# Will this change to a Trainium2 kernel pass its check?

The kernel runs 3 model parts in a row (switch, bloom560, glmedge) on the 8 cores of one Trainium2 chip. It is written with Tile and Bass and kept as a source tree under src/, which a build step joins into one file. The check builds it, runs it in the instruction-level simulator with the race detector on, and compares the outputs with a reference. The source before the change passes.

## The change

~~~diff
--- a/src/bloom/inputs.py
+++ b/src/bloom/inputs.py
@@ -3,11 +3,10 @@
 from src.common.linear import accumulate, evacuate
 from src.common.stream import Load, matrix
 BL_LOADS = [
-    Load("bl_wo", "sw.proj", matrix("bloom560_w_o"), 4, (0, 4)),
-    Load("bl_wo", "experts", matrix("bloom560_w_o"), 4, (4, 8)),
+    Load("bl_wo", "experts", matrix("bloom560_w_o"), 4),
     Load("bl_up", "experts", matrix("bloom560_w_up"), 2),
     Load("bl_down", "bl.qkv", matrix("bloom560_w_down"), 4, (0, 12)),
-    Load("bl_down", "bl.hot", matrix("bloom560_w_down"), 4, (12, 16)),
+    Load("bl_down", "bl.proj", matrix("bloom560_w_down"), 4, (12, 16)),
 ]
 def clear_folded(env, b):
     for key, slot in (("tail", "bl_tail"), ("ga", "bl_ga"), ("ba", "bl_ba")):
--- a/src/bloom/mlp.py
+++ b/src/bloom/mlp.py
@@ -64,7 +64,7 @@
 def odd_half(env, b, n):
     part = slice(n * 512, (n + 1) * 512)
     return b["link"].to_all(env.g["all"][:, part], b["y1"][0:HALF, part], [0, 1])
-def even_tokens(env, b):
+def even_tokens(env, b, home):
     for f in range(AHEAD, KF):
         up(env, b, f, of_both(b, False), lambda h: h[:, 2:4, :][:, ::-1, :])
         if f == AHEAD:
@@ -73,6 +73,7 @@
                 fold(env, i, "act")
     env.nc.scalar.preload_act_table_set(EXP_LN)
     b["link"].run(odd_half(env, b, 1))
+    b["link"].run(home())
     return sums(env, b, False, 0)
 def last_sums(env, b):
     sums(env, b, False, 1)()
--- a/src/bloom/output.py
+++ b/src/bloom/output.py
@@ -2,6 +2,10 @@
 from src.common.exchange import root_stores
 from src.common.kinds import P
 from src.common.order import by_place
+def clear(env, b, g):
+    g["y"] = env.sb("gl_y")
+    env.nc.gpsimd.memset(g["y"][:], 0.0)
+    env.nc.gpsimd.memset(b["every"][HALF:P, :, 512:1024], 0.0)
 def parts(env, b):
     (odd, _), (even, _) = by_place(env.outs[1], "i r d")
     return {"odd": (b["every"][0:HALF, :, :], b["y1"][0:HALF, :], odd)} | {
--- a/src/bloom/plan.py
+++ b/src/bloom/plan.py
@@ -38,6 +38,6 @@
     Slot("bl_theirs", (D,), "bl.hot", "gl.out"),
     Slot("bl_from", (D,), "bl.proj", "gl.out"),
     Slot("bl_y1", (D,), "bl.hot", "gl.out"),
-    Slot("bl_y1_every", (8, D), "bl.proj", "gl.out"),
+    Slot("bl_every", (8, D), "sw.combine", "gl.out"),
 ]
 
--- a/src/bloom/project.py
+++ b/src/bloom/project.py
@@ -4,8 +4,8 @@
 from src.common.kinds import ACT, ALU
 from src.common.linear import accumulate, halves, keep_warm
 def open_link(env, b, g):
-    b["pair"], b["from"], b["every"] = env.sb("bl_pair"), env.sb("bl_from"), env.sb("bl_y1_every")
-    env.nc.gpsimd.memset(b["every"][64:128, :, 512:1024], 0.0)
+    b["pair"], b["from"] = env.sb("bl_pair"), env.sb("bl_from")
+    g["all"], g["parts"] = env.sb("gl_all"), env.sb("gl_parts")
     b["link"] = Link(env, [b["pair"][:, 1].rearrange("p k t -> p (k t)"), b["from"][:], g["all"][:], g["parts"][:, :, :],
                            b["every"][:, :, :], g["y"][:, :, :]], 12, tied=False)
 def project_out(env, b):
--- a/src/bloom/qkv.py
+++ b/src/bloom/qkv.py
@@ -1,11 +1,12 @@
-from src.bloom.config import KQ
+from src.bloom.config import KQ, NEW
 from src.common.exchange import Link
 from src.common.kinds import F32, P
 from src.common.linear import evacuate, two_turns
 PARTS = ((0, 1), (1, 3), (3, 6))
 def open_share(env, t, b):
-    b["hall"], t["every"] = [env.sb(f"bl_hall{part}") for part in range(len(PARTS))], env.sb("sw_y0_every")
-    b["share"] = Link(env, [*(tile[:].rearrange("p r k t -> p r (k t)") for tile in b["hall"]), t["every"][:, :, :]],
+    b["hall"], b["every"] = [env.sb(f"bl_hall{part}") for part in range(len(PARTS))], env.sb("bl_every")
+    t["every"] = b["every"][:, :, 0:NEW]
+    b["share"] = Link(env, [*(tile[:].rearrange("p r k t -> p r (k t)") for tile in b["hall"]), t["every"]],
                       len(PARTS) + 1, stream="bloom")
 def share(env, t, b):
     link = b["share"]
@@ -13,7 +14,7 @@
                                 b["ht"][:, first:last, :].rearrange("p k t -> p (k t)"), "repeat", "R p x -> S p R x")
                  for tile, (first, last) in zip(b["hall"], PARTS)]:
         mark()
-    link.run(link.to_root(t["every"][:, :, :], t["y0"][:]))
+    link.run(link.to_root(t["every"], t["y0"][:]))
     link.close()
 class Projections:
     def __init__(self, env, b):
--- a/src/common/attention.py
+++ b/src/common/attention.py
@@ -87,7 +87,7 @@
         if step.finish:
             step.finish(self.bank)
             self.bank = None
-    def run(self, extra):
+    def run(self, extra, late=()):
         n, self.bank = len(self.units), None
         self.scores(0)
         for i in range(n + 5):
@@ -97,6 +97,8 @@
                 self.softmax(i)
             if i < len(extra):
                 extra[i]()
+            if n <= i < n + len(late):
+                late[i - n]()
             if n <= i < n + 3:
                 self.idle(2 if i == n else 1)
             if 3 <= i < n + 3:
--- a/src/common/exchange.py
+++ b/src/common/exchange.py
@@ -1,6 +1,7 @@
 from concourse.bass import Dst, RemoteDMATransfer, Src
 from src.common.kinds import GROUPS
 from src.common.routes import CROSSING, ENGINE_PAIRS, FAN_ENGINES, arms, engines_between, peer_of, rank_of, reach
+RING = 13
 class Link:
     def __init__(self, env, buffers, count=1, stream=None, tied=True):
         self.env = env
@@ -9,7 +10,6 @@
         self.cc = self.guard.__enter__()
         self.sems = list(self.cc.sems)
     def close(self):
-        assert not self.sems
         self.guard.__exit__(None, None, None)
     def take(self, count=1):
         taken, self.sems = self.sems[:count], self.sems[count:]
--- a/src/glm/inputs.py
+++ b/src/glm/inputs.py
@@ -1,9 +1,9 @@
 from src.common.stream import Load, matrix
 GL_LOADS = [
     Load("gl_gate", "bl.qkv", matrix("glmedge_w_gate"), 4),
-    Load("gl_up", "bl.proj", matrix("glmedge_w_up"), 4, (0, 12)),
+    Load("gl_up", "bl.proj", matrix("glmedge_w_up"), 4, (0, 8)),
+    Load("gl_up", "bl.hot", matrix("glmedge_w_up"), 4, (8, 16)),
     Load("gl_down", "bl.hot", matrix("glmedge_w_down"), 2, (0, 4)),
     Load("gl_down", "gl.hidden", matrix("glmedge_w_down"), 2, (4, 6)),
 ]
-GL_FIRST = [Load("gl_up", "bl.hot", matrix("glmedge_w_up"), 4, (12, 16))]
 
--- a/src/glm/output.py
+++ b/src/glm/output.py
@@ -2,9 +2,6 @@
 from src.common.kinds import ALU, F32, P
 from src.common.linear import accumulate
 from src.glm.config import OUT
-def clear(env, g):
-    g["all"], g["parts"], g["y"] = (env.sb(f"gl_{n}") for n in ("all", "parts", "y"))
-    env.nc.gpsimd.memset(g["y"][:], 0.0)
 def spread(env, b, g):
     return b["link"].broadcast(g["parts"][:], g["part"][:], "rearrange", "R p (S n) -> S p R n")
 def total(env, g):
--- a/src/glm/plan.py
+++ b/src/glm/plan.py
@@ -16,6 +16,6 @@
     Slot("gl_part", (D,), "gl.down", "gl.out"),
     Slot("gl_parts", (8, OUT), "bl.proj", "gl.out"),
     Slot("gl_sum", (OUT,), "gl.out", "gl.out"),
-    Slot("gl_y", (8, OUT), "bl.proj", "gl.out"),
+    Slot("gl_y", (8, OUT), "bl.attn", "gl.out"),
 ]
 
--- a/src/schedule.py
+++ b/src/schedule.py
@@ -28,7 +28,7 @@
          "bl.cold", "gl.hidden", "gl.down", "bl.last", "gl.out"]
 def run(tc, ins, outs):
     slots = COMMON_SLOTS + SW_SLOTS + BL_SLOTS + GL_SLOTS + attention_slots("sw") + attention_slots("bl")
-    env = Env(tc, ins, outs, slots, ORDER, sw_inputs.SW_LOADS + gl_inputs.GL_FIRST + bl_inputs.BL_LOADS + gl_inputs.GL_LOADS)
+    env = Env(tc, ins, outs, slots, ORDER, sw_inputs.SW_LOADS + bl_inputs.BL_LOADS + gl_inputs.GL_LOADS)
     with tc.manual_schedule():
         switch(env)
         bloom(env)
@@ -57,25 +57,23 @@
     bl_inputs.alibi(env, b)
     env.enter("sw.attn")
     t["v"] = env.sb("sw_v")
-    sw_attend.attend(env, t, sw_qkv.values(env, t))
+    sw_attend.attend(env, t, sw_qkv.values(env, t), sw_route.busiest(env, t))
     sw_attend.swap(env, t)
     env.enter("sw.proj")
+    sw_route.load_most(env, t)
     env.vec.turn(LATE, late, "v_late")
-    keep_warm(env, 3, "wide")
-    sw_route.busiest(env, t)
     sw_route.setup(env, t)
     keep_warm(env, 5)
     sw_project.project_out(env, t)
+    sw_combine.more_rounds(env, t)
     first = sw_experts.one_round(env, t, meanwhile=lambda: while_tokens_travel(env))
     env.enter("sw.combine")
-    sw_combine.more_rounds(env, t)
     bl_qkv.open_share(env, t, b)
-    keep_warm(env, 13, "wide")
+    keep_warm(env, 9, "wide")
     sw_combine.output(env, t, first, bl_norm.watch_first(env, t))
 def while_tokens_travel(env):
-    sw_route.turn_pickers(env, env.t)
     bl_inputs.load_rows(env, env.b)
-    keep_warm(env, 10)
+    keep_warm(env, 5)
     bl_inputs.fold(env, env.b)
 def bloom(env):
     t, b = env.t, env.b
@@ -90,23 +88,23 @@
     env.enter("bl.attn")
     bl_attend.open_swap(env, b)
     sw_combine.store(env, t)
+    bl_output.clear(env, b, env.g)
     bl_attend.attend(env, b, rest_of_v)
     bl_attend.swap(env, b)
+    env.enter("bl.proj")
+    bl_project.open_link(env, b, env.g)
     keep_warm(env, 12)
-    env.enter("bl.proj")
-    gl_output.clear(env, env.g)
-    bl_project.open_link(env, b, env.g)
     bl_project.project_out(env, b)
     env.enter("bl.hot")
     bl_mlp.odd_tokens(env, b)
     env.enter("bl.cold")
-    b["use"] = bl_mlp.even_tokens(env, b)
+    b["use"] = bl_mlp.even_tokens(env, b, lambda: bl_output.home(env, b, "odd"))
 def glm(env):
     b, g = env.b, env.g
     env.enter("gl.hidden")
     gl_prep.turn(env, g)
     b["use"]()
-    b["link"].run(bl_mlp.swap(b, False, 0), bl_output.home(env, b, "odd"))
+    b["link"].run(bl_mlp.swap(b, False, 0))
     gl_prep.scales(env, g)
     bl_output.store(env, b, "odd")
     gl_hidden.hidden(env, g)
--- a/src/switch/attend.py
+++ b/src/switch/attend.py
@@ -1,12 +1,12 @@
 import concourse.bass as bass
 from src.common.attention import Pipeline, Step, Unit
-from src.common.exchange import Link
+from src.common.exchange import RING, Link
 from src.common.kinds import P
 def prepare(env, t):
     t["mix_t"], t["mix_in"] = env.sb("sw_mix_t"), env.sb("sw_mix_in")
-    t["swap"] = Link(env, [t["mix_in"][:]])
+    t["swap"] = Link(env, [t["mix_in"][:]], RING)
     env.nc.gpsimd.memset(t["mix_t"][64:128, :, :], 0.0)
-def attend(env, t, extra):
+def attend(env, t, extra, late):
     nc = env.nc
     mix_t = t["mix_t"]
     def flip(i):
@@ -28,7 +28,7 @@
                     bias[:, first - P * i:first - P * i + 1024], 1024, head)
     steps = [Step([unit(i, head) for head in range(2 if i < 4 else 1)], flip(i), finish(i) if i % 4 == 3 else None)
              for i in range(8)]
-    Pipeline(env, "sw", steps).run(extra)
+    Pipeline(env, "sw", steps).run(extra, late)
 def swap(env, t):
     t["swap"].broadcast(t["mix_in"][:], t["mix_t"][:], "rearrange", "R p S t -> S p R t")()
     t["swap"].close()
--- a/src/switch/combine.py
+++ b/src/switch/combine.py
@@ -2,12 +2,13 @@
 from src.common.order import by_place
 from src.switch.config import ROUNDS, SLOTS
 from src.switch.experts import gather, one_round
-from src.switch.route import next_round
+from src.switch.route import to_round
 def more_rounds(env, t):
     with env.tc.If(t["most_here"] > SLOTS):
         for _ in range(ROUNDS - 1):
-            next_round(env, t)
+            to_round(env, t, 1)
             gather(env, t, t["x2"], *one_round(env, t))
+        to_round(env, t, 1 - ROUNDS)
 def output(env, t, first, then):
     t["y0"] = env.sb("sw_y0")
     gather(env, t, t["y0"], *first, then)
--- a/src/switch/experts.py
+++ b/src/switch/experts.py
@@ -3,6 +3,7 @@
 from src.common.linear import accumulate, evacuate, halves
 from src.common.pipe import Job, Pipe
 from src.switch.config import D, EXPERTS, KD, KF, SLOTS, STACK
+from src.switch.route import turn_pickers
 COLS = EXPERTS * SLOTS
 HALF = SLOTS // STACK
 def dispatch(env, t):
@@ -70,6 +71,7 @@
     t["back"] = [env.sb(f"sw_back{j}") for j in range(STACK)]
     t["home"] = [env.sb(f"sw_home{j}" if meanwhile else f"sw_home_more{j}") for j in range(STACK)]
     dispatch(env, t)
+    turn_pickers(env, t)
     if meanwhile:
         env.w.open("experts", env.arrived(t["in"]))
         meanwhile()
--- a/src/switch/inputs.py
+++ b/src/switch/inputs.py
@@ -6,7 +6,7 @@
     Load("sw_gate", "start", matrix("switch_w_gate", 0), 2),
     Load("sw_up", "start", matrix("switch_w_up", 0), 2),
     Load("sw_down", "start", matrix("switch_w_down", 0), 3, (0, 6)),
-    Load("sw_down", "experts", matrix("switch_w_down", 0), 3, (6, 12)),
+    Load("sw_down", "sw.proj", matrix("switch_w_down", 0), 3, (6, 12)),
 ]
 def load_tokens(env, t):
     nc = env.nc
--- a/src/switch/plan.py
+++ b/src/switch/plan.py
@@ -30,17 +30,16 @@
     Slot("sw_h2", (D,), "sw.proj", "sw.combine"),
     Slot("sw_gates", (8, EXPERTS), "sw.norm", "sw.combine"),
     Slot("sw_gown", (EXPERTS,), "sw.norm", "sw.combine"),
-    Slot("sw_each", (EXPERTS,), "sw.proj", "sw.combine"),
-    Slot("sw_by_core", (16,), "sw.proj", "sw.combine"),
-    Slot("sw_mask", (8, EXPERTS), "sw.proj", "sw.combine"),
+    Slot("sw_each", (EXPERTS,), "sw.attn", "sw.combine"),
+    Slot("sw_by_core", (16,), "sw.attn", "sw.combine"),
+    Slot("sw_mask", (8, EXPERTS), "sw.attn", "sw.combine"),
     Slot("sw_mown", (EXPERTS,), "sw.proj", "sw.combine"),
-    Slot("sw_most", (2,), "sw.proj", "sw.combine", "f32"),
-    Slot("sw_rounds", (1,), "sw.proj", "sw.combine", "i32"),
+    Slot("sw_most", (2,), "sw.attn", "sw.combine", "f32"),
+    Slot("sw_rounds", (1,), "sw.attn", "sw.combine", "i32"),
     Slot("sw_pos", (EXPERTS,), "sw.proj", "sw.combine", "f32"),
     Slot("sw_pick", (SLOT_COLS,), "sw.proj", "sw.combine"),
     Slot("sw_gpick", (STACK, 128), "sw.proj", "sw.combine"),
     Slot("sw_gpick_t", (STACK, 128), "sw.proj", "sw.combine"),
-    Slot("sw_gpick_t_more", (STACK, 128), "sw.combine", "sw.combine"),
     Slot("sw_out", (8, KD * SLOTS), "sw.proj", "sw.combine"),
     Slot("sw_in", (8, KD * SLOTS), "sw.proj", "sw.combine"),
     Slot("sw_gate", (KD, F), "sw.norm", "sw.combine"),
@@ -50,8 +49,7 @@
     Slot("sw_act", (SLOT_COLS,), "sw.proj", "sw.combine", "f32", bufs=4),
     *(Slot(f"sw_back{j}", (D,), "sw.proj", "sw.combine") for j in range(STACK)),
     *(Slot(f"sw_home{j}", (D,), "sw.proj", "sw.combine") for j in range(STACK)),
-    *(Slot(f"sw_home_more{j}", (D,), "sw.combine", "sw.combine") for j in range(STACK)),
+    *(Slot(f"sw_home_more{j}", (D,), "sw.proj", "sw.proj") for j in range(STACK)),
     Slot("sw_y0", (D,), "sw.combine", "bl.attn"),
-    Slot("sw_y0_every", (8, D), "sw.combine", "bl.attn"),
 ]
 
--- a/src/switch/route.py
+++ b/src/switch/route.py
@@ -1,26 +1,27 @@
 from src.common.kinds import ALU, AX, BF16, F32, P, bcast
-from src.common.linear import keep_warm
 from src.switch.config import EXPERTS, SLOTS, STACK
 FAR = 4096.0
 def busiest(env, t):
     nc = env.nc
-    t["mask"], each, t["most"] = env.sb("sw_mask"), env.sb("sw_each"), env.sb("sw_most")
-    nc.vector.tensor_scalar(out=t["mask"][:], in0=t["gates"][:], scalar1=0.0, scalar2=None, op0=ALU.not_equal)
-    with nc.allow_low_precision("counts up to 8"):
-        nc.vector.reduce_sum(out=each[:], in_=t["mask"][:].rearrange("p n e -> p e n"), axis=AX.X)
-    ps = env.ps("low", [P, EXPERTS], F32)
-    nc.tensor.matmul(ps[:], lhsT=env.consts.block[:], rhs=each[:], start=True, stop=True)
-    keep_warm(env, 4, "wide")
-    nc.vector.reduce_max(out=t["most"][:, 0:1], in_=ps[:], axis=AX.X)
-    flat = env.sb("sw_by_core")
-    nc.vector.tensor_copy(out=flat[:, 0:1], in_=t["most"][:, 0:1])
-    row = env.ps("low", [P, P], F32)
-    nc.tensor.matmul(row[0:1, :], lhsT=flat[:, 0:1], rhs=env.consts.ident[:], start=True, stop=True)
-    keep_warm(env, 2, "wide")
-    nc.vector.reduce_max(out=t["most"][0:1, 1:2], in_=row[0:1, :], axis=AX.X)
-    t["rounds"] = env.sb("sw_rounds")
-    nc.vector.tensor_copy(out=t["rounds"][0:1, :], in_=t["most"][0:1, 1:2])
-    t["most_here"] = nc.values_load(t["rounds"][0:1, 0:1], min_val=0, max_val=P)
+    t["mask"], t["each"], t["most"], t["flat"], t["rounds"] = (
+        env.sb("sw_" + n) for n in ("mask", "each", "most", "by_core", "rounds"))
+    def mask():
+        nc.vector.tensor_scalar(out=t["mask"][:], in0=t["gates"][:], scalar1=0.0, scalar2=None, op0=ALU.not_equal)
+        with nc.allow_low_precision("counts up to 8"):
+            nc.vector.reduce_sum(out=t["each"][:], in_=t["mask"][:].rearrange("p n e -> p e n"), axis=AX.X)
+    def by_core():
+        ps = env.ps("mid", [P, EXPERTS], F32)
+        nc.tensor.matmul(ps[:], lhsT=env.consts.block[:], rhs=t["each"][:], start=True, stop=True)
+        nc.vector.reduce_max(out=t["most"][:, 0:1], in_=ps[:], axis=AX.X)
+        nc.vector.tensor_copy(out=t["flat"][:, 0:1], in_=t["most"][:, 0:1])
+    def most():
+        row = env.ps("mid", [P, P], F32)
+        nc.tensor.matmul(row[0:1, :], lhsT=t["flat"][:, 0:1], rhs=env.consts.ident[:], start=True, stop=True)
+        nc.vector.reduce_max(out=t["most"][0:1, 1:2], in_=row[0:1, :], axis=AX.X)
+        nc.vector.tensor_copy(out=t["rounds"][0:1, :], in_=t["most"][0:1, 1:2])
+    return [mask, by_core, most]
+def load_most(env, t):
+    t["most_here"] = env.nc.values_load(t["rounds"][0:1, 0:1], min_val=0, max_val=P)
 def places(env, t):
     nc = env.nc
     t["mown"], t["pos"] = env.sb("sw_mown"), env.sb("sw_pos")
@@ -39,8 +40,8 @@
         out=gpick[:].rearrange("p j (e c) -> p e j c", e=EXPERTS),
         in0=pick[:].rearrange("p (e j c) -> p e j c", e=EXPERTS, j=STACK),
         in1=t["gown"][:].unsqueeze(2).unsqueeze(3).broadcast_to([P, EXPERTS, STACK, SLOTS // STACK]), op=ALU.mult)
-def turn_pickers(env, t, more=""):
-    t["gpick_t"] = env.sb("sw_gpick_t" + more)
+def turn_pickers(env, t):
+    t["gpick_t"] = env.sb("sw_gpick_t")
     flipped = env.ps("low", [P, STACK, P], BF16)
     for j in range(STACK):
         env.nc.tensor.transpose(flipped[:, j, :], t["gpick"][:, j, :], env.consts.ident[:])
@@ -50,8 +51,7 @@
     for n in ("pick", "gpick"):
         t[n] = env.sb("sw_" + n)
     pickers(env, t)
-def next_round(env, t):
-    env.nc.vector.tensor_scalar(out=t["pos"][:], in0=t["pos"][:], scalar1=-float(SLOTS), scalar2=None, op0=ALU.add)
+def to_round(env, t, step):
+    env.nc.vector.tensor_scalar(out=t["pos"][:], in0=t["pos"][:], scalar1=-float(SLOTS) * step, scalar2=None, op0=ALU.add)
     pickers(env, t)
-    turn_pickers(env, t, "_more")
 
~~~

## Review

The change moves tiles, loads, exchanges and the routing count between phases. The first question is how src/schedule.py orders the phases and the calls, since each slot's span is named by phases, while a load names a window such as "sw.proj" or "experts".

~~~text
$ cat -n src/schedule.py | sed -n '1,80p'
1	from src.bloom import attend as bl_attend
2	from src.bloom import inputs as bl_inputs
3	from src.bloom import mlp as bl_mlp
4	from src.bloom import norm as bl_norm
5	from src.bloom import output as bl_output
6	from src.bloom import project as bl_project
7	from src.bloom import qkv as bl_qkv
8	from src.bloom.plan import BL_SLOTS
9	from src.common.env import Env
10	from src.common.linear import keep_warm
11	from src.common.plan import COMMON_SLOTS, attention_slots
12	from src.common.vectors import LATE
13	from src.glm import down as gl_down
14	from src.glm import hidden as gl_hidden
15	from src.glm import inputs as gl_inputs
16	from src.glm import output as gl_output
17	from src.glm import prep as gl_prep
18	from src.glm.plan import GL_SLOTS
19	from src.switch import attend as sw_attend
20	from src.switch import combine as sw_combine
21	from src.switch import experts as sw_experts
22	from src.switch import inputs as sw_inputs
23	from src.switch import project as sw_project
24	from src.switch import qkv as sw_qkv
25	from src.switch import route as sw_route
26	from src.switch.plan import SW_SLOTS
27	ORDER = ["sw.norm", "sw.qkv", "sw.attn", "sw.proj", "sw.combine", "bl.norm", "bl.qkv", "bl.attn", "bl.proj", "bl.hot",
28	         "bl.cold", "gl.hidden", "gl.down", "bl.last", "gl.out"]
29	def run(tc, ins, outs):
30	    slots = COMMON_SLOTS + SW_SLOTS + BL_SLOTS + GL_SLOTS + attention_slots("sw") + attention_slots("bl")
31	    env = Env(tc, ins, outs, slots, ORDER, sw_inputs.SW_LOADS + gl_inputs.GL_FIRST + bl_inputs.BL_LOADS + gl_inputs.GL_LOADS)
32	    with tc.manual_schedule():
33	        switch(env)
34	        bloom(env)
35	        glm(env)
36	    env.close()
37	def switch(env):
38	    t, b = env.t, env.b
39	    env.enter("sw.norm")
40	    sw_inputs.load_tokens(env, t)
41	    sw_inputs.load_attention(env, t)
42	    env.find_core()
43	    env.consts.first()
44	    sw_inputs.load_tables(env, t)
45	    sw_inputs.load_own(env, t)
46	    late = env.vec.load(LATE, "v_late_rows")
47	    env.w.open("start")
48	    sw_qkv.norm(env, t)
49	    sw_qkv.gained_weights(env, t)
50	    env.consts.rest()
51	    sw_attend.prepare(env, t)
52	    bl_inputs.clear_folded(env, b)
53	    bl_inputs.load_folded(env, b)
54	    env.enter("sw.qkv")
55	    sw_qkv.project(env, t)
56	    env.consts.orders()
57	    bl_inputs.alibi(env, b)
58	    env.enter("sw.attn")
59	    t["v"] = env.sb("sw_v")
60	    sw_attend.attend(env, t, sw_qkv.values(env, t))
61	    sw_attend.swap(env, t)
62	    env.enter("sw.proj")
63	    env.vec.turn(LATE, late, "v_late")
64	    keep_warm(env, 3, "wide")
65	    sw_route.busiest(env, t)
66	    sw_route.setup(env, t)
67	    keep_warm(env, 5)
68	    sw_project.project_out(env, t)
69	    first = sw_experts.one_round(env, t, meanwhile=lambda: while_tokens_travel(env))
70	    env.enter("sw.combine")
71	    sw_combine.more_rounds(env, t)
72	    bl_qkv.open_share(env, t, b)
73	    keep_warm(env, 13, "wide")
74	    sw_combine.output(env, t, first, bl_norm.watch_first(env, t))
75	def while_tokens_travel(env):
76	    sw_route.turn_pickers(env, env.t)
77	    bl_inputs.load_rows(env, env.b)
78	    keep_warm(env, 10)
79	    bl_inputs.fold(env, env.b)
80	def bloom(env):
~~~

Lines 27 to 74 give the phase order and the switch call order: more_rounds stands in sw.combine, while the change puts it before one_round. So t["x2"] and `first` are built in another order. What do more_rounds, output and the rest of combine.py use at that point?

~~~text
$ cat -n src/switch/combine.py | sed -n '1,50p'
1	from src.common.exchange import root_stores
2	from src.common.order import by_place
3	from src.switch.config import ROUNDS, SLOTS
4	from src.switch.experts import gather, one_round
5	from src.switch.route import next_round
6	def more_rounds(env, t):
7	    with env.tc.If(t["most_here"] > SLOTS):
8	        for _ in range(ROUNDS - 1):
9	            next_round(env, t)
10	            gather(env, t, t["x2"], *one_round(env, t))
11	def output(env, t, first, then):
12	    t["y0"] = env.sb("sw_y0")
13	    gather(env, t, t["y0"], *first, then)
14	def store(env, t):
15	    root_stores(env, [(out, t["every"][part, :, :]) for out, part in by_place(env.outs[0], "i r d")])
~~~

The change also moves turn_pickers into one_round, right after dispatch. Which tiles, links and engines do dispatch, gather and one_round in experts.py use, and in which order?

~~~text
$ cat -n src/switch/experts.py | sed -n '1,80p'
1	from src.common.exchange import Link
2	from src.common.kinds import ACT, ALU, F32, P
3	from src.common.linear import accumulate, evacuate, halves
4	from src.common.pipe import Job, Pipe
5	from src.switch.config import D, EXPERTS, KD, KF, SLOTS, STACK
6	COLS = EXPERTS * SLOTS
7	HALF = SLOTS // STACK
8	def dispatch(env, t):
9	    out = t["out"][:].rearrange("p e (k s) -> p k e s", k=KD)
10	    for k in range(0, KD, 2):
11	        ps = env.ps("low" if k == 2 else "mid", [P, 2, COLS], F32)
12	        for i in range(2):
13	            accumulate(env, ps[:, i, :], [(t["h2"][:, (k + i) * P:(k + i + 1) * P], t["pick"][:])])
14	        evacuate(env, out[:, k:k + 2, :, :], ps[:].rearrange("p k (e s) -> p k e s", e=EXPERTS), "act" if k == 2 else "dve")
15	    link = Link(env, [t["in"][:]])
16	    link.broadcast(t["in"][:], t["out"][:], "rearrange", "R p S x -> S p R x")()
17	    link.close()
18	RING = ["mid", "low", "mid", "low"]
19	def hidden_jobs(env, t, acts):
20	    nc = env.nc
21	    inp = t["in"][:].rearrange("p r (k s) -> p k r s", k=KD)
22	    def job(f):
23	        def product(bank):
24	            for i, w in enumerate((env.w["sw_gate"], env.w["sw_up"])):
25	                _, last = accumulate(env, bank[:, i * COLS:(i + 1) * COLS].rearrange("p (r s) -> p r s", r=8), (
26	                    (w[:, k, f * P:(f + 1) * P], inp[:, k, :, :]) for k in range(KD)))
27	            return last
28	        def relu(bank, i):
29	            return nc.scalar.activation(out=acts[i % len(RING)][:], in_=bank[:, 0:COLS], func=ACT.Relu)
30	        def times(bank, i):
31	            g, u = (x.rearrange("p (r j c) -> p r j c", r=8, j=STACK)
32	                    for x in (acts[i % len(RING)][:], bank[:, COLS:2 * COLS]))
33	            out = t["hid"][:, f, :].rearrange("p (j r c) -> p r j c", j=STACK, r=8)
34	            return nc.vector.tensor_tensor(out=out, in0=g, in1=u, op=ALU.mult)
35	        return Job(product, [("act", relu), ("dve", times)])
36	    return [job(f) for f in range(KF)]
37	def result_jobs(env, t, pipe):
38	    def job(j, n):
39	        part = slice(n * 384, (n + 1) * 384)
40	        def product(bank):
41	            pairs = [(t["hid"][:, f, j * P:(j + 1) * P], env.w["sw_down"][:, f, part]) for f in range(KF)]
42	            if j == n == 0:
43	                return pipe.sum_behind(bank[:, 0:384], pairs, "dve", 1, 0)
44	            return accumulate(env, bank[:, 0:384], pairs)[1]
45	        on = "act" if n else "dve"
46	        return Job(product, [(on, lambda bank, i: evacuate(env, t["back"][j][:, part], bank[:, 0:384], on))],
47	                   finishes=(t["back"][j],))
48	    return [job(j, n) for j in range(STACK) for n in range(2)]
49	def mlp(env, t):
50	    acts = [env.sb("sw_act") for _ in RING]
51	    tiles = [t["hid"], t["in"], *t["back"], *acts, *(env.w["sw_" + n] for n in ("gate", "up", "down"))]
52	    pipe = Pipe(env, "experts", RING, tiles)
53	    pipe.run(hidden_jobs(env, t, acts) + result_jobs(env, t, pipe))
54	    link = Link(env, [home[:] for home in t["home"]], STACK)
55	    for mark in [link.broadcast(home[:], back[:], "rearrange", "R (S c) d -> S (R c) d")
56	                 for home, back in zip(t["home"], t["back"])]:
57	        mark()
58	    link.close()
59	def gather(env, t, out, home, gpick_t, then=lambda n: None):
60	    def product(ps, n):
61	        accumulate(env, ps[:], ((gpick_t[:, j, :], home[j][:, n * 384:(n + 1) * 384]) for j in range(STACK)))
62	    def add(ps, n):
63	        part = slice(n * 384, (n + 1) * 384)
64	        env.nc.vector.tensor_tensor(out=out[:, part], in0=ps[:], in1=t["x2"][:, part], op=ALU.add)
65	        then(n)
66	    halves(env, D, product, add)
67	def one_round(env, t, meanwhile=None):
68	    for n in ("out", "in", "hid"):
69	        t[n] = env.sb("sw_" + n)
70	    t["back"] = [env.sb(f"sw_back{j}") for j in range(STACK)]
71	    t["home"] = [env.sb(f"sw_home{j}" if meanwhile else f"sw_home_more{j}") for j in range(STACK)]
72	    dispatch(env, t)
73	    if meanwhile:
74	        env.w.open("experts", env.arrived(t["in"]))
75	        meanwhile()
76	    mlp(env, t)
77	    assert HALF == 16
78	    return t["home"], t["gpick_t"]
~~~

A negated step in to_round is meant to bring the positions back for the first round. How do setup, places and pickers in route.py compute pos, pick and gpick, and does anything there get modified in place?

~~~text
$ cat -n src/switch/route.py | sed -n '1,60p'
1	from src.common.kinds import ALU, AX, BF16, F32, P, bcast
2	from src.common.linear import keep_warm
3	from src.switch.config import EXPERTS, SLOTS, STACK
4	FAR = 4096.0
5	def busiest(env, t):
6	    nc = env.nc
7	    t["mask"], each, t["most"] = env.sb("sw_mask"), env.sb("sw_each"), env.sb("sw_most")
8	    nc.vector.tensor_scalar(out=t["mask"][:], in0=t["gates"][:], scalar1=0.0, scalar2=None, op0=ALU.not_equal)
9	    with nc.allow_low_precision("counts up to 8"):
10	        nc.vector.reduce_sum(out=each[:], in_=t["mask"][:].rearrange("p n e -> p e n"), axis=AX.X)
11	    ps = env.ps("low", [P, EXPERTS], F32)
12	    nc.tensor.matmul(ps[:], lhsT=env.consts.block[:], rhs=each[:], start=True, stop=True)
13	    keep_warm(env, 4, "wide")
14	    nc.vector.reduce_max(out=t["most"][:, 0:1], in_=ps[:], axis=AX.X)
15	    flat = env.sb("sw_by_core")
16	    nc.vector.tensor_copy(out=flat[:, 0:1], in_=t["most"][:, 0:1])
17	    row = env.ps("low", [P, P], F32)
18	    nc.tensor.matmul(row[0:1, :], lhsT=flat[:, 0:1], rhs=env.consts.ident[:], start=True, stop=True)
19	    keep_warm(env, 2, "wide")
20	    nc.vector.reduce_max(out=t["most"][0:1, 1:2], in_=row[0:1, :], axis=AX.X)
21	    t["rounds"] = env.sb("sw_rounds")
22	    nc.vector.tensor_copy(out=t["rounds"][0:1, :], in_=t["most"][0:1, 1:2])
23	    t["most_here"] = nc.values_load(t["rounds"][0:1, 0:1], min_val=0, max_val=P)
24	def places(env, t):
25	    nc = env.nc
26	    t["mown"], t["pos"] = env.sb("sw_mown"), env.sb("sw_pos")
27	    nc.vector.tensor_scalar(out=t["mown"][:], in0=t["gown"][:], scalar1=0.0, scalar2=None, op0=ALU.not_equal)
28	    ps = env.ps("low", [P, EXPERTS], F32)
29	    nc.tensor.matmul(ps[:], lhsT=env.consts.before[:], rhs=t["mown"][:], start=True, stop=True)
30	    nc.vector.tensor_scalar(out=t["pos"][:], in0=t["mown"][:], scalar1=-FAR, scalar2=FAR, op0=ALU.mult, op1=ALU.add)
31	    nc.vector.tensor_tensor(out=t["pos"][:], in0=t["pos"][:], in1=ps[:], op=ALU.add)
32	def pickers(env, t):
33	    nc = env.nc
34	    pick, gpick = t["pick"], t["gpick"]
35	    view = pick[:].rearrange("p (e s) -> p e s", e=EXPERTS)
36	    count = env.consts.count[:, 0:SLOTS].unsqueeze(1).broadcast_to([P, EXPERTS, SLOTS])
37	    nc.vector.tensor_tensor(out=view, in0=count, in1=bcast(t["pos"][:], SLOTS), op=ALU.is_equal)
38	    nc.vector.tensor_tensor(
39	        out=gpick[:].rearrange("p j (e c) -> p e j c", e=EXPERTS),
40	        in0=pick[:].rearrange("p (e j c) -> p e j c", e=EXPERTS, j=STACK),
41	        in1=t["gown"][:].unsqueeze(2).unsqueeze(3).broadcast_to([P, EXPERTS, STACK, SLOTS // STACK]), op=ALU.mult)
42	def turn_pickers(env, t, more=""):
43	    t["gpick_t"] = env.sb("sw_gpick_t" + more)
44	    flipped = env.ps("low", [P, STACK, P], BF16)
45	    for j in range(STACK):
46	        env.nc.tensor.transpose(flipped[:, j, :], t["gpick"][:, j, :], env.consts.ident[:])
47	    env.nc.vector.tensor_copy(out=t["gpick_t"][:], in_=flipped[:])
48	def setup(env, t):
49	    places(env, t)
50	    for n in ("pick", "gpick"):
51	        t[n] = env.sb("sw_" + n)
52	    pickers(env, t)
53	def next_round(env, t):
54	    env.nc.vector.tensor_scalar(out=t["pos"][:], in0=t["pos"][:], scalar1=-float(SLOTS), scalar2=None, op0=ALU.add)
55	    pickers(env, t)
56	    turn_pickers(env, t, "_more")
~~~

The change removes the assertion in Link.close and opens the switch's swap link with RING = 13 semaphores. How do Link, its take, its guards and its exchanges count the semaphores?

~~~text
$ cat -n src/common/exchange.py | sed -n '1,80p'
1	from concourse.bass import Dst, RemoteDMATransfer, Src
2	from src.common.kinds import GROUPS
3	from src.common.routes import CROSSING, ENGINE_PAIRS, FAN_ENGINES, arms, engines_between, peer_of, rank_of, reach
4	class Link:
5	    def __init__(self, env, buffers, count=1, stream=None, tied=True):
6	        self.env = env
7	        self.guard = env.tc.collective(replica_groups=GROUPS, shared_outs=buffers, sems=count, stream=stream,
8	                                       alternate_barrier_sems=not tied)
9	        self.cc = self.guard.__enter__()
10	        self.sems = list(self.cc.sems)
11	    def close(self):
12	        assert not self.sems
13	        self.guard.__exit__(None, None, None)
14	    def take(self, count=1):
15	        taken, self.sems = self.sems[:count], self.sems[count:]
16	        assert len(taken) == count, "open the link with more semaphores"
17	        return taken
18	    def broadcast(self, dst, src, kind, pattern):
19	        (sem,) = self.take()
20	        count = self.cc.remote_dma_broadcast_einops(dst, src, remote_sem=sem, **{kind: pattern})
21	        return lambda: self.cc.wait_inc(sem, count, acquire=[dst])
22	    def run(self, *steps):
23	        for arm in arms(self.env):
24	            for send, _ in steps:
25	                send(arm)
26	        for _, mark in steps:
27	            mark()
28	    def to_peer(self, dst, src):
29	        (sem,) = self.take()
30	        def send(arm):
31	            peer, mask = peer_of(arm)
32	            self.cc.remote_dma(dst, src, remote_sem=sem, pid=peer.pnc, routing_id=peer.rid, dma_engine_mask=mask)
33	        return send, lambda: self.cc.wait_inc(sem, 16, acquire=[dst])
34	    def to_all(self, dst, src, senders):
35	        (sem,) = self.take()
36	        rows = src.shape[0]
37	        def send(arm):
38	            if rank_of(arm) in senders:
39	                first = senders.index(rank_of(arm)) * rows
40	                self.cc.remote_dma_fused(fan_out(arm, sem, dst[first:first + rows], src))
41	        return send, lambda: self.cc.wait_inc(sem, len(senders) * FAN_ENGINES, acquire=[dst])
42	    def to_root(self, every, mine):
43	        (sem,) = self.take()
44	        def send(arm):
45	            root, mask = reach(arm, 0)
46	            self.cc.remote_dma(every[:, rank_of(arm), :], mine, remote_sem=sem, pid=root.pnc, routing_id=root.rid,
47	                               dma_engine_mask=mask)
48	            if not rank_of(arm):
49	                self.cc.wait_inc(sem, sum(engines_between(r, 0) for r in range(8)), acquire=[every])
50	        return send, lambda: None
51	def root_stores(env, stores):
52	    for arm in arms(env):
53	        if not rank_of(arm):
54	            for out, src in stores:
55	                env.nc.gpsimd.dma_start(out=out, in_=src)
56	def fan_out(arm, recv, slot, src):
57	    near, far = ([pair for pair in ENGINE_PAIRS if bool(pair & CROSSING) == crosses] for crosses in (False, True))
58	    sends = []
59	    for to in range(8):
60	        core, _ = reach(arm, to)
61	        mask = (near if to // 4 == rank_of(arm) // 4 else far).pop()
62	        sends.append(RemoteDMATransfer(srcs=[Src(src)], dma_engine_mask=mask,
63	                                       dsts=[Dst(slot, rid=core.rid, pnc=core.pnc, write_sem=recv.sem)]))
64	    return sends
~~~

The change places many tiles by new slot spans. To what does env.py hand the slot spans, the tiles and the PSUM banks?

~~~text
$ cat -n src/common/env.py | sed -n '1,80p'
1	from contextlib import ExitStack
2	from concourse import mybir
3	from src.common.arena import Arena
4	from src.common.consts import Consts
5	from src.common.stream import Stream
6	from src.common.vectors import Vectors
7	class Env:
8	    def __init__(self, tc, ins, outs, slots, order, loads):
9	        self.tc, self.nc, self.ins, self.outs = tc, tc.nc, ins, outs
10	        self.stack, self.pipe_sems, self.pipe_set = ExitStack(), {}, 0
11	        self.arena = Arena(self, slots, order)
12	        self.w = Stream(self, loads)
13	        self.vec = Vectors(self)
14	        self.consts = Consts(self)
15	        self.t, self.b, self.g = {}, {}, {}
16	    def find_core(self):
17	        self.pid = self.nc.partition_id(engines=[mybir.EngineType.Pool, mybir.EngineType.DVE, mybir.EngineType.SP])
18	        self.half = self.pid & 1
19	    def enter(self, stage):
20	        self.arena.enter(stage)
21	    def pipe_sem(self, key):
22	        if key not in self.pipe_sems:
23	            self.pipe_sems[key] = self.tc.alloc_semaphore("_".join(str(x) for x in key))
24	        return self.pipe_sems[key]
25	    def next_pipe_set(self):
26	        self.pipe_set = 1 - self.pipe_set
27	        return self.pipe_set
28	    def arrived(self, tile):
29	        note, one = self.sb("c_note"), tile[tuple(slice(0, 1) for _ in tile.shape)]
30	        return self.nc.gpsimd.tensor_copy(out=note[0:1, :], in_=one.rearrange(" ".join("abcde"[:len(one.shape)]) + " -> a (" + " ".join("bcde"[:len(one.shape) - 1]) + ")"))
31	    def sb(self, name):
32	        return self.arena.sbuf(name)
33	    def ps(self, name, shape, dtype):
34	        return self.arena.psum(name, shape, dtype)
35	    def close(self):
36	        self.stack.close()
~~~

Lines 10 to 34 of env.py hand placement to Arena, and combine.py, experts.py and route.py show that x2, pos, pick, gpick and the slots of out, in, hid and back are shared by all rounds, while home has slots of its own in the extra rounds. How does Arena place SBUF and PSUM tiles and enter a phase?

~~~text
$ cat -n src/common/arena.py | sed -n '1,80p'
1	from dataclasses import dataclass
2	from math import prod
3	from concourse import mybir
4	from src.common.kinds import BF16, F32, P
5	SBUF_BYTES = 212_863 // 32 * 32
6	SIZE = {"bf16": 2, "f32": 4, "i32": 4}
7	BANKS = {"wide": (0, 2, 2), "mid": (4, 1, 2), "low": (6, 1, 2)}
8	BANK_BYTES = 2048
9	@dataclass
10	class Slot:
11	    name: str
12	    shape: tuple
13	    first: str
14	    last: str
15	    dtype: str = "bf16"
16	    bufs: int = 1
17	    parts: int = P
18	    @property
19	    def bytes(self):
20	        return -(-prod(self.shape) * SIZE[self.dtype] // 32) * 32
21	def place(slots, order):
22	    at = {stage: i for i, stage in enumerate(order)}
23	    spans = {s.name: (at[s.first], at[s.last]) for s in slots}
24	    assert len(spans) == len(slots), "two slots have one name"
25	    placed, offsets = [], {}
26	    for s in sorted(slots, key=lambda s: (spans[s.name][0] - spans[s.name][1], -s.bytes * s.bufs)):
27	        a, b = spans[s.name]
28	        taken = sorted((o, o + n) for o, n, c, d in placed if c <= b and a <= d)
29	        off = 0
30	        for lo, hi in taken:
31	            if off + s.bytes * s.bufs <= lo:
32	                break
33	            off = max(off, hi)
34	        assert off + s.bytes * s.bufs <= SBUF_BYTES, f"{s.name}: {off} + {s.bytes * s.bufs} bytes do not fit"
35	        placed.append((off, s.bytes * s.bufs, a, b))
36	        offsets[s.name] = off
37	    return offsets
38	class Arena:
39	    def __init__(self, env, slots, order):
40	        self.slots = {s.name: s for s in slots}
41	        self.offsets = place(slots, order)
42	        self.types = {"bf16": BF16, "f32": F32, "i32": mybir.dt.int32}
43	        self.pool = env.stack.enter_context(env.tc.tile_pool(name="arena", bufs=1))
44	        self.banks = env.stack.enter_context(env.tc.psum_pool(name="banks", bufs=1))
45	        self.order, self.now, self.count = list(order), 0, 0
46	    def enter(self, stage):
47	        self.now += 1
48	        assert self.order[self.now - 1] == stage, f"stage {stage} is out of order"
49	    def sbuf(self, name):
50	        s = self.slots[name]
51	        now = self.order[self.now - 1]
52	        live = self.order[self.order.index(s.first):self.order.index(s.last) + 1]
53	        assert now in live, f"{name} lives in {live}, not in {now}"
54	        self.count += 1
55	        return self.pool.tile(
56	            [s.parts, *s.shape], self.types[s.dtype], name=f"{name}_{self.count}", tag=name, bufs=s.bufs,
57	            offset=self.offsets[name])
58	    def psum(self, name, shape, dtype):
59	        first, banks, bufs = BANKS[name]
60	        self.count += 1
61	        assert prod(shape[1:]) * (4 if dtype == F32 else 2) <= banks * BANK_BYTES
62	        return self.banks.tile(
63	            shape, dtype, name=f"{name}_{self.count}", tag=name, bufs=bufs, offset=first * BANK_BYTES,
64	            padded_shape=[P, banks * BANK_BYTES // (4 if dtype == F32 else 2)] if len(shape) == 2 else None)
~~~

The changed attend of the switch calls Pipeline.run with late steps that take "mid" banks while units are in flight. Which PSUM banks does Pipeline use?

~~~text
$ cat -n src/common/attention.py | sed -n '1,80p'
1	from dataclasses import dataclass
2	from typing import Any, Callable
3	from src.common.kinds import ACT, ALU, BF16, F32, P, bcast
4	HEAD = 64
5	@dataclass
6	class Unit:
7	    q: Any
8	    k: Callable
9	    v: Callable
10	    bias: Any
11	    width: int
12	    place: int = 0
13	class Step:
14	    def __init__(self, units, flip: Callable, finish: Callable = None):
15	        self.units, self.flip, self.finish = units, flip, finish
16	        self.out = self.total = None
17	class Pipeline:
18	    def __init__(self, env, layer, steps):
19	        self.env, self.nc, self.layer, self.steps = env, env.nc, layer, steps
20	        self.units = [(step, unit) for step in steps for unit in step.units]
21	        self.s_ps, self.p, self.t_ps, self.pt = {}, {}, {}, {}
22	    def sb(self, name):
23	        return self.env.sb(f"{self.layer}_at_{name}")
24	    def scores(self, i):
25	        unit = self.units[i][1]
26	        ps = self.s_ps[i] = self.env.ps("wide", [P, 1024], F32)
27	        self.nc.tensor.matmul(ps[:, 0:512], lhsT=self.env.consts.ident[:], rhs=self.env.consts.warm[:], start=True,
28	                              stop=True)
29	        for n in range(0, unit.width, 512):
30	            w = min(512, unit.width - n)
31	            mm = self.nc.tensor.matmul(ps[:, n:n + w], lhsT=unit.q, rhs=unit.k(n // 512, w), start=True, stop=True)
32	            if i == n == 0:
33	                self.env.w.open(f"{self.layer}.attn", mm)
34	    def idle(self, turns):
35	        ps = self.env.ps("wide", [P, 1024], F32)
36	        for _ in range(turns):
37	            self.nc.tensor.matmul(ps[:, 0:512], lhsT=self.env.consts.ident[:], rhs=self.env.consts.warm[:], start=True,
38	                                  stop=True)
39	    def softmax(self, i):
40	        step, unit = self.units[i]
41	        w, s, top = unit.width, self.sb("s"), self.sb("top")
42	        self.nc.vector.tensor_tensor_reduce(out=s[:, :w], in0=self.s_ps.pop(i)[:, :w], in1=unit.bias, scale=-1.0,
43	                                            scalar=3.0e38, op0=ALU.add, op1=ALU.min, accum_out=top[:])
44	        if step.total is None:
45	            step.total = self.sb("sum")
46	        p = self.p[i] = self.sb("p")
47	        self.nc.scalar.activation(out=p[:, :w], in_=s[:, :w], func=ACT.Exp, bias=top[:], scale=-1.0,
48	                                  accum_out=step.total[:, unit.place:unit.place + 1])
49	    def flip(self, i):
50	        p = self.p.pop(i)
51	        ps = self.t_ps[i] = self.env.ps("mid", [P, 8, P], BF16)
52	        for j in range(self.units[i][1].width // P):
53	            self.nc.tensor.transpose(ps[:, j, :], p[:, j * P:(j + 1) * P], self.env.consts.ident[:])
54	    def cut(self, i):
55	        tiles = self.units[i][1].width // P
56	        return tiles if tiles < 4 else (tiles + 1) // 2
57	    def copy(self, i, on):
58	        tiles, cut = self.units[i][1].width // P, self.cut(i)
59	        if on == "act":
60	            self.pt[i] = self.sb("pt")
61	            if cut < tiles:
62	                self.nc.scalar.copy(out=self.pt[i][:, cut:tiles, :], in_=self.t_ps[i][:, cut:tiles, :])
63	        else:
64	            self.nc.vector.tensor_copy(out=self.pt[i][:, :cut, :], in_=self.t_ps.pop(i)[:, :cut, :])
65	    def values(self, i):
66	        step, unit = self.units[i]
67	        if step.out is None:
68	            step.out = self.env.ps("low", [P, len(step.units), HEAD], F32)
69	        pt, tiles = self.pt.pop(i), unit.width // P
70	        for j in range(tiles):
71	            self.nc.tensor.matmul(step.out[:, unit.place, :], lhsT=pt[:, j, :], rhs=unit.v(j), start=j == 0,
72	                                  stop=j == tiles - 1)
73	    def last_of_step(self, i):
74	        return 0 <= i < len(self.units) and self.units[i][0].units[-1] is self.units[i][1]
75	    def scale(self, i):
76	        step, n = self.units[i][0], len(self.units[i][0].units)
77	        inv = self.sb("inv")
78	        self.nc.vector.reciprocal(out=inv[:, :n], in_=step.total[:, :n])
79	        step.mix = self.sb("mix")
80	        self.nc.vector.tensor_tensor(out=step.mix[:, :n * HEAD].rearrange("p (n c) -> p n c", n=n), in0=step.out[:],
~~~

place in arena.py (lines 21 to 37) is first fit by descending span, with an assertion at SBUF_BYTES; tiles are placed by slot. Hazards so far: H1 the late "mid" banks in Pipeline; H2 RING = 13 in the swap link; H3 tile reuse in reordered rounds; H4 bl_every's clear against the store and arrivals; H5 the earlier home; H6 moved loads; H7 SBUF placement. How does Pipeline.run order late steps and banks?

~~~text
$ cat -n src/common/attention.py | sed -n '74,125p'
74	        return 0 <= i < len(self.units) and self.units[i][0].units[-1] is self.units[i][1]
75	    def scale(self, i):
76	        step, n = self.units[i][0], len(self.units[i][0].units)
77	        inv = self.sb("inv")
78	        self.nc.vector.reciprocal(out=inv[:, :n], in_=step.total[:, :n])
79	        step.mix = self.sb("mix")
80	        self.nc.vector.tensor_tensor(out=step.mix[:, :n * HEAD].rearrange("p (n c) -> p n c", n=n), in0=step.out[:],
81	                                     in1=bcast(inv[:, :n], HEAD), op=ALU.mult)
82	    def end(self, i):
83	        step = self.units[i][0]
84	        if self.bank is None:
85	            self.bank = self.env.ps("low", [P, 4, P], F32)
86	        step.flip(self.bank, step.mix)
87	        if step.finish:
88	            step.finish(self.bank)
89	            self.bank = None
90	    def run(self, extra):
91	        n, self.bank = len(self.units), None
92	        self.scores(0)
93	        for i in range(n + 5):
94	            if i + 1 < n:
95	                self.scores(i + 1)
96	            if i < n:
97	                self.softmax(i)
98	            if i < len(extra):
99	                extra[i]()
100	            if n <= i < n + 3:
101	                self.idle(2 if i == n else 1)
102	            if 3 <= i < n + 3:
103	                self.values(i - 3)
104	            if 1 <= i <= n:
105	                self.flip(i - 1)
106	            if self.last_of_step(i - 3):
107	                self.scale(i - 3)
108	            if 1 <= i <= n:
109	                self.copy(i - 1, "act")
110	            if 2 <= i <= n:
111	                self.copy(i - 2, "dve")
112	            if i == n:
113	                self.copy(n - 1, "dve")
114	            if self.last_of_step(i - 4):
115	                self.end(i - 4)
~~~

With the change, run puts flip(11) after late step 0 and no flip after it, as 12 units end at i = 12, so H1 leaves "mid" to the late steps. For H4 and H5: which halves and columns of bl_every do home, even_half, store and last use?

~~~text
$ cat -n src/bloom/output.py | sed -n '1,40p'
1	from src.bloom.mlp import HALF, finish
2	from src.common.exchange import root_stores
3	from src.common.kinds import P
4	from src.common.order import by_place
5	def parts(env, b):
6	    (odd, _), (even, _) = by_place(env.outs[1], "i r d")
7	    return {"odd": (b["every"][0:HALF, :, :], b["y1"][0:HALF, :], odd)} | {
8	        n: (b["every"][HALF:P, :, cols], b["y1"][HALF:P, cols], even[:, :, cols])
9	        for n, cols in enumerate((slice(0, 512), slice(512, 1024)))}
10	def home(env, b, part):
11	    every, mine, _ = parts(env, b)[part]
12	    return b["link"].to_root(every, mine)
13	def store(env, b, part):
14	    every, _, out = parts(env, b)[part]
15	    root_stores(env, [(out, every)])
16	def even_half(env, b):
17	    finish(env, b, False, 0)
18	    b["link"].run(home(env, b, 0))
19	    store(env, b, 0)
20	def last(env, b, g):
21	    finish(env, b, False, 1)
22	    b["link"].run(b["link"].to_root(g["y"][:, :, :], g["sum"][:]), home(env, b, 1))
23	    every, _, out = parts(env, b)[1]
24	    env.nc.scalar.dma_start(out=out, in_=every)
25	    env.nc.sync.dma_start(out=env.outs[2][:, :].rearrange("t (r n) -> t r n", r=8), in_=g["y"][:, :, :])
26	    b["link"].close()
~~~

output.py reads rows HALF:P of every, so the clear covers what last stores off the root. For H5, what does mlp.py write into y1[0:HALF] and y1's other half, and which instructions stand before the moved home in even_tokens?

~~~text
$ cat -n src/bloom/mlp.py | sed -n '1,80p'
1	from src.bloom.config import KD, KF
2	from src.common.consts import EXP_LN
3	from src.common.kinds import ACT, ALU, F32, P
4	from src.common.linear import accumulate
5	from src.glm.config import KH
6	from src.glm.fold import fold
7	AHEAD = 8
8	HALF = P // 2
9	def up(env, b, f, tokens, blocks):
10	    b["turn"] += 1
11	    bank = env.ps("low" if b["turn"] % 2 else "mid", [P, 2, HALF], F32)
12	    accumulate(env, bank[:], ((env.w["bl_up"][:, k, f * P:(f + 1) * P], tokens(k)) for k in range(KD)))
13	    env.nc.scalar.activation(out=blocks(b["hid"][:, f, :].rearrange("p (a t) -> p a t", t=HALF)), in_=bank[:],
14	                             func=ACT.Gelu_apprx_tanh, bias=env.vec["bloom560_b_up"][:, f:f + 1])
15	def of(b, who):
16	    return lambda k: b["pair"][:, who, k, :].rearrange("p (a t) -> p a t", t=HALF)
17	def of_both(b, odd):
18	    part = slice(0, HALF) if odd else slice(HALF, P)
19	    return lambda k: b["pair"][:, :, k, part]
20	def sums(env, b, odd, n):
21	    part, cols = slice(n * 512, (n + 1) * 512), slice(0, P) if odd else slice(P, 2 * P)
22	    bank = env.ps("wide", [P, 1024], F32)
23	    accumulate(env, bank[:, 0:512], ((b["hid"][:, f, cols], env.w["bl_down"][:, f, part]) for f in range(KF)))
24	    def use():
25	        own, theirs = (slice(0, HALF), slice(HALF, P))[::1 if odd else -1]
26	        env.nc.scalar.copy(out=b["theirs"][theirs, part], in_=bank[theirs, 0:512])
27	        env.nc.vector.tensor_tensor(out=b["x2"][own, part], in0=bank[own, 0:512], in1=b["x2"][own, part], op=ALU.add)
28	    return use
29	def swap(b, odd, n):
30	    own, theirs = (slice(0, HALF), slice(HALF, P))[::1 if odd else -1]
31	    part = slice(n * 512, (n + 1) * 512)
32	    return b["link"].to_peer(b["from"][own, part], b["theirs"][theirs, part])
33	def finish(env, b, odd, n):
34	    own, part = slice(0, HALF) if odd else slice(HALF, P), slice(n * 512, (n + 1) * 512)
35	    return env.nc.vector.tensor_tensor(out=b["y1"][own, part], in0=b["x2"][own, part], in1=b["from"][own, part], op=ALU.add)
36	def odd_tokens(env, b):
37	    b["hid"], b["theirs"], b["y1"], b["turn"] = env.sb("bl_hid"), env.sb("bl_theirs"), env.sb("bl_y1"), 0
38	    env.w.open("bl.hot", env.arrived(b["pair"][:, 1]))
39	    tiles = iter(range(2 * KH))
40	    def folds(f, at):
41	        if f in at:
42	            fold(env, next(tiles), at[f])
43	    for f in range(AHEAD):
44	        up(env, b, f, of(b, 0), lambda h: h[:, 0::3, :])
45	        folds(f, {0: "dve", 3: "dve", 6: "dve"})
46	    for f in range(AHEAD):
47	        up(env, b, f, of(b, 1), lambda h: h[:, 1:3, :])
48	        folds(f, {1: "act", 4: "dve", 6: "act"})
49	    for f in range(AHEAD, KF):
50	        up(env, b, f, of_both(b, True), lambda h: h[:, 0:2, :])
51	        folds(f, {9: "dve", 11: "act", 13: "dve", 15: "act"})
52	    rest = [("act", "dve", "dve"), ("act", "act")]
53	    for n in range(2):
54	        use = sums(env, b, True, n)
55	        for i, on in enumerate(rest[n]):
56	            fold(env, next(tiles), on)
57	            if n and i == 0:
58	                finish(env, b, True, 0)
59	        use()
60	        if n == 0:
61	            b["link"].run(swap(b, True, 0))
62	    b["link"].run(swap(b, True, 1), odd_half(env, b, 0))
63	    b["last_fold"] = [*tiles]
64	def odd_half(env, b, n):
65	    part = slice(n * 512, (n + 1) * 512)
66	    return b["link"].to_all(env.g["all"][:, part], b["y1"][0:HALF, part], [0, 1])
67	def even_tokens(env, b):
68	    for f in range(AHEAD, KF):
69	        up(env, b, f, of_both(b, False), lambda h: h[:, 2:4, :][:, ::-1, :])
70	        if f == AHEAD:
71	            finish(env, b, True, 1)
72	            for i in b["last_fold"]:
73	                fold(env, i, "act")
74	    env.nc.scalar.preload_act_table_set(EXP_LN)
75	    b["link"].run(odd_half(env, b, 1))
76	    return sums(env, b, False, 0)
77	def last_sums(env, b):
78	    sums(env, b, False, 1)()
79	    b["link"].run(swap(b, False, 1))
~~~

The swap, finish and odd_half lines of mlp.py put both finishes of y1[0:HALF] before the moved home. For H3 and H6: in src/switch/project.py, which instruction opens the sw.proj window and does project_out finish x2 and h2 before the rounds, which now follow at once?

~~~text
$ cat -n src/switch/project.py | sed -n '1,60p'
1	from src.common.kinds import ALU
2	from src.common.linear import accumulate, halves
3	from src.common.norms import rms_scale, sum_squares
4	from src.switch.config import D, EPS
5	HALF = D // 2
6	def project_out(env, t):
7	    nc = env.nc
8	    x2, sums, h2 = env.sb("sw_x2"), env.sb("sw_sums"), env.sb("sw_h2")
9	    part = [slice(n * HALF, (n + 1) * HALF) for n in range(2)]
10	    def product(ps, n):
11	        first, _ = accumulate(env, ps[:], ((t["mix_in"][:, c, :], t["wo"][:, c, part[n]]) for c in range(8)))
12	        if n == 0:
13	            env.w.open("sw.proj", first)
14	    def residual(ps, n):
15	        nc.vector.tensor_tensor(out=x2[:, part[n]], in0=ps[:], in1=t["own"][:, part[n]], op=ALU.add)
16	        sum_squares(env, sums[:, n:n + 1], x2[:, part[n]], env.sb("sw_sq2")[:])
17	    halves(env, D, product, residual)
18	    scale = env.sb("sw_ss2")
19	    rms_scale(env, scale[:], sums, D, EPS)
20	    for n in range(2):
21	        nc.vector.scalar_tensor_tensor(out=h2[:, part[n]], in0=x2[:, part[n]], scalar=scale[:], in1=t["gm"][:, part[n]],
22	                                       op0=ALU.mult, op1=ALU.mult)
23	    t["x2"], t["h2"] = x2, h2
~~~

project_out stores x2 and h2 whole (lines 8 to 23) and opens sw.proj at its first product, so H3 and H6 have both before the rounds. H1, H3 and H5 are closed by the lines read, H6 only for the opening of sw.proj; the other moved loads, the strided shared buffer, semaphore slots around the If and the smallest gaps of placement stay partly open. Does the check of the changed kernel bear out a pass?

## Verdict

1. The change moves the busiest count into attention's tail, the extra rounds before the first, home earlier, some loads, and joins two tiles in bl_every.
2. Late steps: 12 units, so attention.py lines 104 to 113 make the last flip at i = 12; the "mid" matmuls come at 13 and 14.
3. Rounds: project.py lines 8 to 23 finish x2 and h2 and open sw.proj, which now loads the second part of sw_down, before the rounds. ROUNDS - 1 steps of -SLOTS and one step back by as much restore pos; pickers rebuild pick and gpick. Each gather reads its own gpick_t before the next.
4. bl_every joins what were formerly separate tiles. Now the clear follows sw_combine.store on the Pool queue and on the same tile, likely with Tile's wait; the link opened afterwards lists every as shared, so its arrivals likely come after the clear.
5. Home: mlp.py makes finish(True, 0) in odd_tokens and finish(True, 1) in even_tokens before it; home fills rows 0:HALF, which the clear leaves alone.
6. The semaphores stay open in part, for the slots around the If.
7. Memory weighs most: first fit of arena.py lines 21 to 37 likely stays below SBUF_BYTES; this stays open, as does the strided shared buffer. Both likely come out well.

Forecast: passes.

## The check

~~~text
tile_stack_switch_bloom560_glmedge.py: 43 modules, 1692 lines
Relative error of output 0 in the simulator: 3.939e-03
Relative error of output 1 in the simulator: 6.662e-03
Relative error of output 2 in the simulator: 7.619e-03
1 passed
~~~

## What the pass rests on

The check passed, so the clear in bl_every did not spoil what sw_combine.store reads; whether order alone protects it was not shown. The clear covers rows 64 to 127 and columns 512 to 1023, while y0 takes columns 0 to 767, so 512 to 767 are common. Does output 0 go wrong when the two calls change places?

Since sw_y0_every was joined with bl_every, the switch's arrived y0 lies in columns 0 to 767 of the tile that bl_output.clear zeroes in rows 64 to 127, columns 512 to 1023. The place of sw_combine.store ahead of that clear is likely what keeps columns 512 to 767 of those rows for output 0. With the clear first, Tile likely orders the memset after the arrivals and the store after the memset, so no race arises and the store on the root writes zeros for half of the rows in those 256 columns.

~~~diff
--- a/src/schedule.py
+++ b/src/schedule.py
@@ -87,8 +87,8 @@
     bl_norm.residual(env, t, b)
     env.enter("bl.attn")
     bl_attend.open_swap(env, b)
+    bl_output.clear(env, b, env.g)
     sw_combine.store(env, t)
-    bl_output.clear(env, b, env.g)
     bl_attend.attend(env, b, rest_of_v)
     bl_attend.swap(env, b)
     env.enter("bl.proj")
~~~

Wrong values are likely: the build and the run should finish with no race report, and the comparison should fail on output 0 with a relative error likely near 0.4, while outputs 1 and 2 should keep their errors.

~~~text
tile_stack_switch_bloom560_glmedge.py: 43 modules, 1692 lines
Relative error of output 0 in the simulator: 4.089e-01
Relative error of output 1 in the simulator: 6.662e-03
Relative error of output 2 in the simulator: 7.619e-03
E   AssertionError: relative error 4.089110e-01 > 2e-2 in output 0
E   assert 0.40891099325214025 < 0.02
1 failed
~~~

## Why

The changed kernel passed. In src/bloom/qkv.py, t["every"] became columns 0 to 767 of bl_every, while bl_output.clear zeroes rows 64 to 127, columns 512 to 1023, so both cover columns 512 to 767 of those rows. In src/schedule.py, sw_combine.store stands ahead of the clear. With only those two calls exchanged, the relative error of output 0 rose from 3.939e-03 to 4.089e-01, and outputs 1 and 2 kept theirs. The runs do not isolate the ring of 13, the reordered rounds, the earlier home, the moved loads or the SBUF placement. Storing the gathered y0 ahead of the memset held, both in one shared tile and, before the change, in two separate slots, whereas clearing the shared tile first gave wrong values in output 0.

Read before the verdict: src/schedule.py:1-80, src/switch/combine.py:1-50, src/switch/experts.py:1-80, src/switch/route.py:1-60, src/common/exchange.py:1-80, src/common/env.py:1-80, src/common/arena.py:1-80, src/common/attention.py:1-80, src/common/attention.py:74-125, src/bloom/output.py:1-40, src/bloom/mlp.py:1-80, src/switch/project.py:1-60.
